# Will this change to a Trainium2 kernel pass its check?

The kernel runs 3 model parts in a row (dcn, ernie, nllbd) on the 8 cores of one Trainium2 chip. It is written with Tile and Bass and kept as a source tree under src/, which a build step joins into one file. The check builds it, runs it in the instruction-level simulator with the race detector on, and compares the outputs with a reference. The source before the change passes.

## The change

~~~diff
--- a/src/common/stream.py
+++ b/src/common/stream.py
@@ -1,6 +1,18 @@
 from concourse import mybir
 from src.common.spmd import span
 SLOT = 8 * 1024
+PIECE = 256
+def short(moves):
+    for dst, src in moves:
+        width = dst.shape[-1]
+        for at in range(0, width, PIECE):
+            cut = (slice(None),) * (len(dst.shape) - 1) + (slice(at, min(at + PIECE, width)),)
+            yield dst[cut], src[cut]
+def fetch(tc, engine, sem, moves, tiles):
+    moves = list(moves)
+    with tc.tile_critical(done={(sem, 16 * len(moves)): tiles}):
+        for dst, src in moves:
+            engine.dma_start(out=dst, in_=src).then_inc(sem, 16)
 class Load:
     def __init__(self, name, shape, parts, slots=1):
         self.name, self.shape, self.parts, self.slots = name, shape, parts, slots
@@ -22,14 +34,11 @@
         self.at[load.name] = at
         return self.tiles[load.name]
     def issue(self, load, tile):
-        sem = self.sems[self.at[load.name]]
-        with self.tc.tile_critical(done={(sem, 16 * len(load.parts)): [tile]}):
-            for view, source in load.parts:
-                self.engine.dma_start(out=view(tile), in_=source).then_inc(sem, 16)
-    def head(self, loads, load_of):
-        for i, load in enumerate(loads):
-            for view, source in load_of(i).parts:
-                self.engine.dma_start(out=view(self.tiles[load.name]), in_=source)
+        moves = short((view(tile), src) for view, src in load.parts)
+        fetch(self.tc, self.engine, self.sems[self.at[load.name]], moves, [tile])
+    def head(self, loads):
+        for load in loads:
+            self.issue(load, self.tiles[load.name])
     def follow(self, loads):
         self.loads += loads
         self.pump()
--- a/src/common/vectors.py
+++ b/src/common/vectors.py
@@ -1,15 +1,18 @@
 from concourse import mybir
+from src.common.stream import fetch
 BF16 = mybir.dt.bfloat16
 class Vectors:
     def __init__(self, k, name, items, engine):
         self.k, self.at, self.rows = k, {}, 0
         self.raw, self.tile = k.new(name + ".rows"), k.new(name + ".cols")
+        moves = []
         for key, views in items:
             self.at[key] = self.rows
             for v in views:
                 n = v.shape[0] // 128
-                engine.dma_start(out=self.raw[self.rows : self.rows + n, :], in_=v.rearrange("(n e) -> n e", e=128))
+                moves.append((self.raw[self.rows : self.rows + n, :], v.rearrange("(n e) -> n e", e=128)))
                 self.rows += n
+        fetch(k.tc, engine, k.tc.alloc_semaphore(name.replace(".", "_")), moves, [self.raw])
     def turn(self, bank):
         n = self.rows
         pt = self.k.arena.bank(bank, (128, n), BF16, name="vecT")
--- a/src/dcn/plan.py
+++ b/src/dcn/plan.py
@@ -9,18 +9,18 @@
     ("dcn.n2", (c.NEXT, 2, c.HALF), BF16, "dcn.load", "dcn.load"),
     ("dcn.vec.rows", (36, 128), BF16, "dcn.load", "dcn.load"),
     ("dcn.vec.cols", (128, 36), F32, "dcn.load", "dcn.d3"),
-    ("dcn.x0o", BLOCK, BF16, "dcn.load", "dcn.c2"),
-    ("dcn.x0p", BLOCK, BF16, "dcn.load", "dcn.c2"),
+    ("dcn.x0o", BLOCK, BF16, "dcn.load", "dcn.d2"),
+    ("dcn.x0p", BLOCK, BF16, "dcn.load", "dcn.d2"),
     ("dcn.x1o", BLOCK, BF16, "dcn.c0", "dcn.c1"),
     ("dcn.x1p", BLOCK, BF16, "dcn.load", "dcn.c1"),
-    ("dcn.x2o", BLOCK, BF16, "dcn.c1", "dcn.c2"),
-    ("dcn.x2p", BLOCK, BF16, "dcn.load", "dcn.c2"),
-    ("dcn.x3o", BLOCK, BF16, "dcn.c2", "dcn.d2"),
+    ("dcn.x2o", BLOCK, BF16, "dcn.c1", "dcn.d2"),
+    ("dcn.x2p", BLOCK, BF16, "dcn.load", "dcn.d2"),
+    ("dcn.x3o", BLOCK, BF16, "dcn.d2", "dcn.d2"),
     ("dcn.h1o", (128, 2 * c.KT, c.ROWS), BF16, "dcn.d1", "dcn.d2"),
     ("dcn.h1p", (128, 2 * c.KT, c.ROWS), BF16, "dcn.load", "dcn.d2"),
     ("dcn.h2o", BLOCK, BF16, "dcn.d2", "dcn.d3"),
     ("dcn.h2p", BLOCK, BF16, "dcn.load", "dcn.d3"),
-    ("dcn.tmp", (128, 2, c.ROWS), BF16, "dcn.load", "dcn.c2"),
+    ("dcn.tmp", (128, 2, c.ROWS), BF16, "dcn.load", "dcn.d2"),
     ("dcn.cen", BLOCK, BF16, "dcn.d2", "dcn.d3"),
     ("dcn.sq", BLOCK, BF16, "dcn.d2", "dcn.d2"),
     ("dcn.stat.o", (128, 2, c.ROWS), F32, "dcn.d2", "dcn.d3"),
@@ -42,5 +42,5 @@
     def d1(i):
         return Load(f"dcn.d1.{i}", shape, rows_own_first(core, w["d1"], c.HALF, slice(i * c.HALF, (i + 1) * c.HALF)))
     d2 = Load("dcn.d2", (4 * c.KT, c.HALF), rows_own_first(core, w["d2"], 2 * c.HALF, full), slots=2)
-    return [square("c0"), d1(0), square("c1"), d1(1), square("c2"), d2, square("d3")]
+    return [square("c0"), d1(0), d1(1), square("c1"), d2, square("c2"), square("d3")]
 
--- a/src/ernie/plan.py
+++ b/src/ernie/plan.py
@@ -6,15 +6,15 @@
 BOTH = (128, 2 * c.KT, c.TOK)
 QKV, ATTN = "ernie.qkv", "late.attn"
 BUFFERS = [
-    ("ernie.vec.rows", (16, 128), BF16, "dcn.load", "dcn.load"),
+    ("ernie.vec.rows", (16, 128), BF16, "dcn.load", "dcn.d3"),
     ("ernie.vec.cols", (128, 16), F32, "dcn.load", "late.mlp"),
-    ("ernie.tab.n", (c.TILE, 4, c.DIM // 2), BF16, "dcn.load", "dcn.load"),
-    ("ernie.tab.d", (c.TILE, 4, c.DIM), BF16, "dcn.load", "dcn.load"),
+    ("ernie.tab.n", (c.TILE, 4, c.DIM // 2), BF16, "dcn.load", "dcn.d3"),
+    ("ernie.tab.d", (c.TILE, 4, c.DIM), BF16, "dcn.load", "dcn.d3"),
     ("ernie.tab", (128, 2, c.TOK), BF16, "dcn.load", QKV),
     ("ernie.tabr", (128, 2, c.TOK), F32, QKV, QKV),
     ("ernie.turn", (128, 128), BF16, "dcn.load", QKV),
-    ("ernie.tq", (128, 2), F32, "dcn.load", "dcn.load"),
-    ("ernie.tk", (128, 4, c.KEYS), F32, "dcn.load", "dcn.load"),
+    ("ernie.tq", (128, 2), F32, "dcn.load", "dcn.d3"),
+    ("ernie.tk", (128, 4, c.KEYS), F32, "dcn.load", "dcn.d3"),
     ("ernie.mask", (128, 2, 4, c.KEYS), BF16, "dcn.load", ATTN),
     ("ernie.sq", BOTH, BF16, QKV, QKV),
     ("ernie.r", (128, c.TOK), F32, QKV, QKV),
--- a/src/ernie/tables.py
+++ b/src/ernie/tables.py
@@ -1,20 +1,23 @@
 import numpy as np
 from concourse import mybir
 from src.common.spmd import span
+from src.common.stream import fetch as fetch_group
 from src.common.vectors import Vectors
 from src.ernie import config as c
 F32, BF16 = mybir.dt.float32, mybir.dt.bfloat16
 ALU = mybir.AluOpType
 def fetch(k, core, engine):
-    n = k.new("ernie.tab.n")
-    for i, name in enumerate(("ernie_cos", "ernie_sin")):
-        for t in range(2):
-            engine.dma_start(out=n[:, 2 * i + t, :], in_=c.rows_of(k.ins[name], t * c.TILE, c.TILE, span(core.pair, 1)))
+    n, tq = k.new("ernie.tab.n"), k.new("ernie.tq")
+    moves = [
+        (n[:, 2 * i + t, :], c.rows_of(k.ins[name], t * c.TILE, c.TILE, span(core.pair, 1)))
+        for i, name in enumerate(("ernie_cos", "ernie_sin"))
+        for t in range(2)
+    ]
     rows = np.arange(c.HEADS * c.ROWS) % c.ROWS * c.STRIDE
     places = rows[None, :, None] + c.ROWS * c.STRIDE * np.arange(2) + np.arange(4)[:, None, None]
     table = k.nc.inline_tensor(places.astype(np.float32))
-    tq = k.new("ernie.tq")
-    engine.dma_start(out=tq[:], in_=table[span(core.pair, 1)].rearrange("o n e -> (o n) e"))
+    moves.append((tq[:], table[span(core.pair, 1)].rearrange("o n e -> (o n) e")))
+    fetch_group(k.tc, engine, k.tc.alloc_semaphore("ernie_tables"), moves, [n, tq])
     own, other = core.halves(c.HALF)
     items = [(n, [k.ins["ernie_" + n][span(own, c.HALF)], k.ins["ernie_" + n][span(other, c.HALF)]]) for n in ("g_a", "g_m")]
     k.ernie_vec = Vectors(k, "ernie.vec", items, engine)
--- a/src/nllbd/memory.py
+++ b/src/nllbd/memory.py
@@ -1,10 +1,12 @@
 from concourse import mybir
+from src.common import stream
 from src.nllbd import config as c
 from src.nllbd import proj
 BF16 = mybir.dt.bfloat16
 def fetch(k, engine):
     n = k.new("nllbd.mem.n")
-    engine.dma_start(out=n[:], in_=k.ins["nllbd_mem"].rearrange("(t p) f -> p t f", p=128))
+    move = n[:], k.ins["nllbd_mem"].rearrange("(t p) f -> p t f", p=128)
+    stream.fetch(k.tc, engine, k.tc.alloc_semaphore("nllbd_mem"), [move], [n])
 def run(k, banks):
     nc, n, t = k.nc, k["nllbd.mem.n"], k.new("nllbd.mem.t")
     for i in range(c.KT):
--- a/src/nllbd/plan.py
+++ b/src/nllbd/plan.py
@@ -14,8 +14,8 @@
     ("nllbd.vec.rows", (ROWS, 128), BF16, "dcn.load", MEM),
     ("nllbd.vec.cols", (128, ROWS), F32, "dcn.load", RUN),
     ("nllbd.rows", (1, len(BIAS_ROWS), 128), BF16, "dcn.load", RUN),
-    ("nllbd.tq", (c.POS, 1), F32, "dcn.load", "dcn.load"),
-    ("nllbd.tk", (c.POS, c.POS), F32, "dcn.load", "dcn.load"),
+    ("nllbd.tq", (c.POS, 1), F32, "dcn.load", MEM),
+    ("nllbd.tk", (c.POS, c.POS), F32, "dcn.load", MEM),
     ("nllbd.mask", (c.POS, c.POS), BF16, "dcn.load", RUN),
     ("nllbd.mem.n", (128, c.MEM_TILES, 1024), BF16, "early.attn", MEM),
     ("nllbd.mem.t", (128, c.KT, c.MEM), BF16, MEM, MEM),
--- a/src/nllbd/tables.py
+++ b/src/nllbd/tables.py
@@ -1,5 +1,6 @@
 import numpy as np
 from concourse import mybir
+from src.common.stream import fetch as fetch_group
 from src.common.vectors import Vectors
 from src.nllbd import config as c
 from src.nllbd import plan
@@ -7,12 +8,12 @@
 def fetch(k, engine):
     items = [(n, [k.ins["nllbd_" + n]]) for n in plan.NORMS + plan.OWN]
     k.nllbd_vec = Vectors(k, "nllbd.vec", items, engine)
-    rows = k.new("nllbd.rows")
-    for i, n in enumerate(plan.BIAS_ROWS):
-        engine.dma_start(out=rows[:, i, :], in_=k.ins["nllbd_" + n].rearrange("(o n) -> o n", o=1))
+    rows, tq = k.new("nllbd.rows"), k.new("nllbd.tq")
+    moves = [(rows[:, i, :], k.ins["nllbd_" + n].rearrange("(o n) -> o n", o=1)) for i, n in enumerate(plan.BIAS_ROWS)]
     places = 2 * np.arange(c.PART)[None, :] + np.arange(2)[:, None]
     table = k.nc.inline_tensor(places.astype(np.float32).reshape(c.POS, 1))
-    engine.dma_start(out=k.new("nllbd.tq")[:], in_=table[:, :])
+    moves.append((tq[:], table[:, :]))
+    fetch_group(k.tc, engine, k.tc.alloc_semaphore("nllbd_tables"), moves, [rows, tq])
 def mask(k):
     tk, m = k.new("nllbd.tk"), k.new("nllbd.mask")
     k.nc.gpsimd.iota(tk[:], pattern=[[1, 2], [2, c.PART]], base=0, channel_multiplier=0, allow_small_or_imprecise_dtypes=True)
--- a/src/schedule.py
+++ b/src/schedule.py
@@ -23,7 +23,7 @@
 BF16 = mybir.dt.bfloat16
 ET = mybir.EngineType
 STAGES = [
-    *("dcn.load", "dcn.c0", "dcn.d1", "dcn.c1", "dcn.c2", "dcn.d2", "dcn.d3", "ernie.qkv"),
+    *("dcn.load", "dcn.c0", "dcn.d1", "dcn.c1", "dcn.d2", "dcn.d3", "ernie.qkv"),
     *("early.attn", "early.mlp", "nllbd.mem", "nllbd.run", "late.attn", "late.mlp"),
 ]
 BESIDE = {
@@ -39,7 +39,7 @@
     return dcn_config.shards() | ernie_config.shards() | nllbd_config.shards()
 def loads(ins, core):
     return dcn_plan.loads(ins, core) + ernie_plan.loads(ins, core) + nllbd_plan.loads(ins, core)
-HEAD = 3
+HEAD = 10
 def run(tc, ins, outs):
     nc = tc.nc
     k = Kernel(tc, ins, outs)
@@ -54,13 +54,13 @@
         shared = [k[n][:] for n in landing] + [k.y0[:, :], k.y1[:, :]]
         x = load.tiles(k)
         k.stream = Stream(tc, k.arena.sbuf_pool, k.arena.where["ring"], RING, nc.sync)
-        head = dcn_plan.loads(ins, Fixed(0))[:HEAD]
+        head = loads(ins, Fixed(0))[:HEAD]
         for one in head:
             k.stream.take(one)
         for arm in tc.SwitchCoreId([ET.SP, ET.Activation], n=NODE):
             me = Fixed(arm.logical % 8)
             load.fetch(k, x, me, [nc.sync, nc.scalar])
-            k.stream.head(head, dcn_plan.loads(ins, me).__getitem__)
+            k.stream.head(loads(ins, me)[:HEAD])
         consts.build(k)
         k.exchange = stack.enter_context(Exchange(tc, sems=32, shared=shared))
         nc.scalar.preload_act_table_set(norms.TABLES)
@@ -69,17 +69,17 @@
 def stages(k, sync):
     nc, early, late = k.nc, ernie_config.EARLY, ernie_config.LATE
     load.turn(k)
-    k.stream.follow(loads(k.ins, sync)[HEAD:])
     k.dcn_vec.turn(6)
     k.dcn_vec.add("d3", "n", dcn_config.KT)
+    ernie_tables.fetch(k, Core(nc.scalar), nc.scalar)
     k.tmp = k.new("dcn.tmp")
     cross.layer(k, 0, [0, 1])
     deep.first(k, 0, [2, 3])
+    k.stream.follow(loads(k.ins, sync)[HEAD:])
+    deep.first(k, 1, [4, 5])
     cross.layer(k, 1, [0, 1])
-    deep.first(k, 1, [4, 5])
+    deep.second(k, 0, 2)
     cross.layer(k, 2, [0, 1])
-    ernie_tables.fetch(k, sync, nc.sync)
-    deep.second(k, 0, 2)
     norm.center(k, 6)
     deep.second(k, 1, 3)
     norm.variance(k, 7)
~~~

## Review

How are the slots, semaphores and the loads of Stream arranged in the stream file, and what did issue and head do before the change?

~~~text
$ cat -n src/common/stream.py | sed -n '1,80p'
1	from concourse import mybir
2	from src.common.spmd import span
3	SLOT = 8 * 1024
4	class Load:
5	    def __init__(self, name, shape, parts, slots=1):
6	        self.name, self.shape, self.parts, self.slots = name, shape, parts, slots
7	class Stream:
8	    def __init__(self, tc, pool, base, slots, engine):
9	        self.tc, self.pool, self.base, self.n, self.engine = tc, pool, base, slots, engine
10	        self.sems = [tc.alloc_semaphore(f"slot{i}") for i in range(slots)]
11	        self.loads, self.cursor = [], 0
12	        self.owner = [None] * slots
13	        self.tiles, self.at = {}, {}
14	    def take(self, load):
15	        at = self.cursor if self.cursor + load.slots <= self.n else 0
16	        if any(self.owner[at : at + load.slots]):
17	            return None
18	        self.owner[at : at + load.slots] = [load.name] * load.slots
19	        self.cursor = (at + load.slots) % self.n
20	        name, dtype = "w_" + load.name.replace(".", "_"), mybir.dt.bfloat16
21	        self.tiles[load.name] = self.pool.tile([128, *load.shape], dtype, name=name, offset=self.base + at * SLOT)
22	        self.at[load.name] = at
23	        return self.tiles[load.name]
24	    def issue(self, load, tile):
25	        sem = self.sems[self.at[load.name]]
26	        with self.tc.tile_critical(done={(sem, 16 * len(load.parts)): [tile]}):
27	            for view, source in load.parts:
28	                self.engine.dma_start(out=view(tile), in_=source).then_inc(sem, 16)
29	    def head(self, loads, load_of):
30	        for i, load in enumerate(loads):
31	            for view, source in load_of(i).parts:
32	                self.engine.dma_start(out=view(self.tiles[load.name]), in_=source)
33	    def follow(self, loads):
34	        self.loads += loads
35	        self.pump()
36	    def pump(self):
37	        while self.loads and (tile := self.take(self.loads[0])) is not None:
38	            self.issue(self.loads.pop(0), tile)
39	    def get(self, name):
40	        assert name in self.tiles, f"{name} is not loaded: the ring is too small or out of order"
41	        return self.tiles[name]
42	    def release(self, *names):
43	        for name in names:
44	            assert name in self.owner, name
45	            self.owner = [None if o == name else o for o in self.owner]
46	        self.pump()
47	def rows_own_first(core, w, half, cols):
48	    n = half // 128
49	    parts = []
50	    for i, start in enumerate(core.halves(half)):
51	        src = w[span(start, half), cols].rearrange("(k p) n -> p k n", p=128)
52	        parts.append((lambda t, i=i: t[:, i * n : (i + 1) * n, :], src))
53	    return parts
~~~

The lines show issue with one wait value of 16 per part on the semaphore of the first slot, and head with bare transfers. What does src/schedule.py set for RING, HEAD, the arms of SwitchCoreId and the stage order?

~~~text
$ cat -n src/schedule.py | sed -n '1,80p'
1	from contextlib import ExitStack
2	from concourse import mybir
3	from src.common import consts, norms
4	from src.common.arena import Arena
5	from src.common.exchange import Exchange
6	from src.common.kernel import Kernel
7	from src.common.routes import NODE
8	from src.common.spmd import Core, Fixed
9	from src.common.stream import SLOT, Stream
10	from src.dcn import config as dcn_config
11	from src.dcn import cross, deep, load, norm
12	from src.dcn import out as dcn_out
13	from src.dcn import plan as dcn_plan
14	from src.ernie import attention, mlp, oproj, qkv
15	from src.ernie import config as ernie_config
16	from src.ernie import out as ernie_out
17	from src.ernie import plan as ernie_plan
18	from src.ernie import tables as ernie_tables
19	from src.nllbd import config as nllbd_config
20	from src.nllbd import inputs, layer, memory
21	from src.nllbd import plan as nllbd_plan
22	from src.nllbd import tables as nllbd_tables
23	BF16 = mybir.dt.bfloat16
24	ET = mybir.EngineType
25	STAGES = [
26	    *("dcn.load", "dcn.c0", "dcn.d1", "dcn.c1", "dcn.c2", "dcn.d2", "dcn.d3", "ernie.qkv"),
27	    *("early.attn", "early.mlp", "nllbd.mem", "nllbd.run", "late.attn", "late.mlp"),
28	]
29	BESIDE = {
30	    "late.attn": {"early.attn", "early.mlp", "nllbd.mem", "nllbd.run"},
31	    "late.mlp": {"early.mlp", "nllbd.mem", "nllbd.run"},
32	}
33	RING = 15
34	def buffers():
35	    ring = [("ring", (128, RING * SLOT // 2), BF16, STAGES[0], STAGES[-1])]
36	    fixed = [(n, s, d, STAGES[0], STAGES[-1]) for n, s, d in consts.BUFFERS]
37	    return ring + fixed + dcn_plan.BUFFERS + ernie_plan.BUFFERS + nllbd_plan.BUFFERS
38	def shards():
39	    return dcn_config.shards() | ernie_config.shards() | nllbd_config.shards()
40	def loads(ins, core):
41	    return dcn_plan.loads(ins, core) + ernie_plan.loads(ins, core) + nllbd_plan.loads(ins, core)
42	HEAD = 3
43	def run(tc, ins, outs):
44	    nc = tc.nc
45	    k = Kernel(tc, ins, outs)
46	    with ExitStack() as stack:
47	        k.arena = Arena(tc, STAGES, buffers(), BESIDE)
48	        k.arena.open(stack)
49	        k.y0 = nc.dram_tensor("y0_rank0", [1024, 1024], BF16)
50	        k.y1 = nc.dram_tensor("y1_rank0", [768, 1024], BF16)
51	        landing = dcn_plan.SHARED + ernie_plan.SHARED + nllbd_plan.SHARED
52	        for name in landing:
53	            k.new(name)
54	        shared = [k[n][:] for n in landing] + [k.y0[:, :], k.y1[:, :]]
55	        x = load.tiles(k)
56	        k.stream = Stream(tc, k.arena.sbuf_pool, k.arena.where["ring"], RING, nc.sync)
57	        head = dcn_plan.loads(ins, Fixed(0))[:HEAD]
58	        for one in head:
59	            k.stream.take(one)
60	        for arm in tc.SwitchCoreId([ET.SP, ET.Activation], n=NODE):
61	            me = Fixed(arm.logical % 8)
62	            load.fetch(k, x, me, [nc.sync, nc.scalar])
63	            k.stream.head(head, dcn_plan.loads(ins, me).__getitem__)
64	        consts.build(k)
65	        k.exchange = stack.enter_context(Exchange(tc, sems=32, shared=shared))
66	        nc.scalar.preload_act_table_set(norms.TABLES)
67	        load.vectors(k, nc.scalar)
68	        stages(k, Core(nc.sync))
69	def stages(k, sync):
70	    nc, early, late = k.nc, ernie_config.EARLY, ernie_config.LATE
71	    load.turn(k)
72	    k.stream.follow(loads(k.ins, sync)[HEAD:])
73	    k.dcn_vec.turn(6)
74	    k.dcn_vec.add("d3", "n", dcn_config.KT)
75	    k.tmp = k.new("dcn.tmp")
76	    cross.layer(k, 0, [0, 1])
77	    deep.first(k, 0, [2, 3])
78	    cross.layer(k, 1, [0, 1])
79	    deep.first(k, 1, [4, 5])
80	    cross.layer(k, 2, [0, 1])
~~~

The schedule gives RING as 15, HEAD as 3, and a switch over cores with the head inside each arm. What shapes, slot counts and parts do the dcn loads have, and which buffers sit in which stages?

~~~text
$ cat -n src/dcn/plan.py | sed -n '1,45p'
1	from concourse import mybir
2	from src.common.stream import Load, rows_own_first
3	from src.dcn import config as c
4	F32, BF16 = mybir.dt.float32, mybir.dt.bfloat16
5	BLOCK = (128, c.KT, c.ROWS)
6	BUFFERS = [
7	    ("dcn.n0", (c.LEAD, 2, c.HALF), BF16, "dcn.load", "dcn.load"),
8	    ("dcn.n1", (c.NEXT, 2, c.HALF), BF16, "dcn.load", "dcn.load"),
9	    ("dcn.n2", (c.NEXT, 2, c.HALF), BF16, "dcn.load", "dcn.load"),
10	    ("dcn.vec.rows", (36, 128), BF16, "dcn.load", "dcn.load"),
11	    ("dcn.vec.cols", (128, 36), F32, "dcn.load", "dcn.d3"),
12	    ("dcn.x0o", BLOCK, BF16, "dcn.load", "dcn.c2"),
13	    ("dcn.x0p", BLOCK, BF16, "dcn.load", "dcn.c2"),
14	    ("dcn.x1o", BLOCK, BF16, "dcn.c0", "dcn.c1"),
15	    ("dcn.x1p", BLOCK, BF16, "dcn.load", "dcn.c1"),
16	    ("dcn.x2o", BLOCK, BF16, "dcn.c1", "dcn.c2"),
17	    ("dcn.x2p", BLOCK, BF16, "dcn.load", "dcn.c2"),
18	    ("dcn.x3o", BLOCK, BF16, "dcn.c2", "dcn.d2"),
19	    ("dcn.h1o", (128, 2 * c.KT, c.ROWS), BF16, "dcn.d1", "dcn.d2"),
20	    ("dcn.h1p", (128, 2 * c.KT, c.ROWS), BF16, "dcn.load", "dcn.d2"),
21	    ("dcn.h2o", BLOCK, BF16, "dcn.d2", "dcn.d3"),
22	    ("dcn.h2p", BLOCK, BF16, "dcn.load", "dcn.d3"),
23	    ("dcn.tmp", (128, 2, c.ROWS), BF16, "dcn.load", "dcn.c2"),
24	    ("dcn.cen", BLOCK, BF16, "dcn.d2", "dcn.d3"),
25	    ("dcn.sq", BLOCK, BF16, "dcn.d2", "dcn.d2"),
26	    ("dcn.stat.o", (128, 2, c.ROWS), F32, "dcn.d2", "dcn.d3"),
27	    ("dcn.stat.p", (128, 2, c.ROWS), F32, "dcn.load", "dcn.d3"),
28	    ("dcn.work", (128, 4, c.ROWS), F32, "dcn.d3", "dcn.d3"),
29	    ("dcn.small", (128, 4, c.ROWS), F32, "dcn.d3", "dcn.d3"),
30	    ("dcn.yo", BLOCK, BF16, "dcn.d3", "late.mlp"),
31	    ("dcn.yp", (128, c.KT, 2 * c.NEXT), BF16, "dcn.load", "ernie.qkv"),
32	    ("dcn.out0", (c.LEAD, c.HALF), BF16, "early.mlp", "early.mlp"),
33	    ("dcn.out1", (c.NEXT, c.HALF), BF16, "early.mlp", "early.mlp"),
34	    ("dcn.out2", (c.NEXT, c.HALF), BF16, "early.mlp", "early.mlp"),
35	]
36	SHARED = ["dcn.x1p", "dcn.x2p", "dcn.h1p", "dcn.h2p", "dcn.stat.p", "dcn.yp"]
37	def loads(ins, core):
38	    w = {n: ins[f"dcn_w_{n}"] for n in ("c0", "c1", "c2", "d1", "d2", "d3")}
39	    full, shape = slice(0, c.HALF), (2 * c.KT, c.HALF)
40	    def square(n):
41	        return Load("dcn." + n, shape, rows_own_first(core, w[n], c.HALF, full))
42	    def d1(i):
43	        return Load(f"dcn.d1.{i}", shape, rows_own_first(core, w["d1"], c.HALF, slice(i * c.HALF, (i + 1) * c.HALF)))
44	    d2 = Load("dcn.d2", (4 * c.KT, c.HALF), rows_own_first(core, w["d2"], 2 * c.HALF, full), slots=2)
45	    return [square("c0"), d1(0), square("c1"), d1(1), square("c2"), d2, square("d3")]
~~~

The dcn plan gives slots=2 for d2 alone among the dcn loads. Which loads of ernie follow the dcn loads, and where do its buffers live?

~~~text
$ cat -n src/ernie/plan.py | sed -n '1,80p'
1	from concourse import mybir
2	from src.common.stream import Load, rows_own_first
3	from src.common.spmd import span
4	from src.ernie import config as c
5	F32, BF16 = mybir.dt.float32, mybir.dt.bfloat16
6	BOTH = (128, 2 * c.KT, c.TOK)
7	QKV, ATTN = "ernie.qkv", "late.attn"
8	BUFFERS = [
9	    ("ernie.vec.rows", (16, 128), BF16, "dcn.load", "dcn.load"),
10	    ("ernie.vec.cols", (128, 16), F32, "dcn.load", "late.mlp"),
11	    ("ernie.tab.n", (c.TILE, 4, c.DIM // 2), BF16, "dcn.load", "dcn.load"),
12	    ("ernie.tab.d", (c.TILE, 4, c.DIM), BF16, "dcn.load", "dcn.load"),
13	    ("ernie.tab", (128, 2, c.TOK), BF16, "dcn.load", QKV),
14	    ("ernie.tabr", (128, 2, c.TOK), F32, QKV, QKV),
15	    ("ernie.turn", (128, 128), BF16, "dcn.load", QKV),
16	    ("ernie.tq", (128, 2), F32, "dcn.load", "dcn.load"),
17	    ("ernie.tk", (128, 4, c.KEYS), F32, "dcn.load", "dcn.load"),
18	    ("ernie.mask", (128, 2, 4, c.KEYS), BF16, "dcn.load", ATTN),
19	    ("ernie.sq", BOTH, BF16, QKV, QKV),
20	    ("ernie.r", (128, c.TOK), F32, QKV, QKV),
21	    ("ernie.gx", BOTH, BF16, QKV, QKV),
22	    ("ernie.kv", (128, 2, c.TOK), BF16, QKV, QKV),
23	    ("ernie.qs", (128, 2, 2, c.TOK), BF16, QKV, QKV),
24	    ("ernie.rope", (128, 2, 2, 2, c.TOK), BF16, QKV, QKV),
25	    ("ernie.kvall", (128, 4, 2, c.TOK), BF16, "dcn.load", ATTN),
26	    ("ernie.vt", (128, c.KEY_TILES, 4, c.KEYS), BF16, QKV, QKV),
27	    ("ernie.v", (128, c.KEY_TILES, c.DIM), BF16, QKV, ATTN),
28	    ("ernie.q", (128, c.UNITS, c.HEADS, c.ROWS), BF16, QKV, ATTN),
29	    ("ernie.st", (128, c.UNITS, 3), F32, QKV, ATTN),
30	    ("ernie.tops", (128, c.UNITS, 2, 2), F32, QKV, ATTN),
31	]
32	SHARED = ["ernie.kvall"]
33	def part_buffers(part):
34	    n, tiles, name = part.n, part.units[0] // 2 + 1, part.name
35	    block, both = (128, c.KT, n), (128, 2 * c.KT, n)
36	    attn, rest = name + ".attn", name + ".mlp"
37	    own = [
38	        ("p", (128, 3, tiles, 128), BF16, attn, attn),
39	        ("pt", (128, 2, tiles, 128), BF16, attn, attn),
40	        ("mo", (128, c.HEADS, n), BF16, attn, rest),
41	        ("x1", block, F32, rest, rest),
42	        ("x1o", block, BF16, rest, rest),
43	        ("gx", both, BF16, rest, rest),
44	        ("sq", both, BF16, rest, rest),
45	        ("r", (128, n), F32, rest, rest),
46	        ("act", (128, 3, part.group, n), BF16, rest, rest),
47	        ("hid", (128, c.MT, n), BF16, rest, rest),
48	        ("part", block, BF16, rest, rest),
49	        ("yo", block, BF16, rest, rest),
50	        *((f"out{i}", (rows, c.HALF), BF16, rest, rest) for i, rows in enumerate(part.tiles)),
51	    ]
52	    landing = [("mp", (128, c.HEADS, n), BF16), ("x1p", block, BF16), ("pp", block, BF16)]
53	    own += [(s, shape, d, "dcn.load", rest) for s, shape, d in landing]
54	    return [(f"{name}.{s}", *spec) for s, *spec in own]
55	BUFFERS += part_buffers(c.EARLY) + part_buffers(c.LATE)
56	SHARED += [f"{p.name}.{s}" for p in (c.EARLY, c.LATE) for s in ("mp", "x1p", "pp")]
57	def loads(ins, core):
58	    w = {n: ins[f"ernie_w_{n}"] for n in ("q", "k", "v", "o", "gate", "up", "down")}
59	    cut = c.HALF
60	    def cols(n, i, width=cut):
61	        return rows_own_first(core, w[n], c.HALF, slice(i * width, (i + 1) * width))
62	    both = [
63	        (lambda t, view=view, i=i: view(t[:, :, i * c.DIM : (i + 1) * c.DIM]), src)
64	        for i, n in enumerate(("k", "v"))
65	        for view, src in cols(n, 0, c.DIM)
66	    ]
67	    out = [Load("ernie.kv", (8, 2 * c.DIM), both)]
68	    out += [Load(f"ernie.q.{i}", (8, cut), cols("q", i)) for i in range(2)]
69	    out += [Load("ernie.o", (16, cut), rows_own_first(core, w["o"], 1024, slice(0, cut)), slots=2)]
70	    for i in range(c.HIDDEN // cut):
71	        out += [Load(f"ernie.{n}.{i}", (8, cut), cols(n, i)) for n in ("gate", "up")]
72	    own, other = core.halves(c.HALF)
73	    for i in range(3):
74	        rows = w["down"][i * 512 : (i + 1) * 512, :]
75	        parts = [
76	            (lambda t, h=h: t[:, :, h * cut : (h + 1) * cut], rows[:, span(at, cut)].rearrange("(k p) n -> p k n", p=128))
77	            for h, at in enumerate((own, other))
78	        ]
79	        out.append(Load(f"ernie.down.{i}", (4, 2 * cut), parts))
80	    return out
~~~

How does the arena place buffers by stage, and what does it make of a buffer whose first and last stage are given?

~~~text
$ cat -n src/common/arena.py | sed -n '1,42p'
1	from concourse import bass, mybir
2	LIMIT = 207 * 1024
3	BANKS = 8
4	BANK_BYTES = 2048
5	def _size(shape, dtype):
6	    n = mybir.dt.size(dtype)
7	    for d in shape[1:]:
8	        n *= d
9	    return -(-n // 64) * 64
10	class Arena:
11	    def __init__(self, tc, stages, buffers, beside):
12	        self.tc, self.where, self.specs, self.when = tc, {}, {}, {}
13	        place = {name: i for i, name in enumerate(stages)}
14	        for name, shape, dtype, first, last in buffers:
15	            assert name not in self.specs, name
16	            self.specs[name] = (shape, dtype)
17	            used = set(stages[place[first] : place[last] + 1])
18	            self.when[name] = used, used.union(*(beside.get(s, ()) for s in used))
19	        self._place()
20	    def _meet(self, a, b):
21	        (a, near_a), (b, near_b) = self.when[a], self.when[b]
22	        return bool(a & near_b or b & near_a)
23	    def _place(self):
24	        size = {n: _size(*spec) for n, spec in self.specs.items()}
25	        for name in sorted(size, key=lambda n: (-size[n], n)):
26	            at = 0
27	            for lo, hi in sorted((self.where[o], self.where[o] + size[o]) for o in self.where if self._meet(o, name)):
28	                if at + size[name] <= lo:
29	                    break
30	                at = max(at, hi)
31	            self.where[name] = at
32	        self.top = max(self.where[n] + size[n] for n in size)
33	        assert self.top <= LIMIT, f"SBUF plan needs {self.top} bytes per partition: {sorted((-s, n) for n, s in size.items())[:50]}"
34	    def open(self, stack):
35	        self.sbuf_pool = stack.enter_context(self.tc.tile_pool(name="arena", bufs=1))
36	        self.psum_pool = stack.enter_context(self.tc.tile_pool(name="banks", bufs=1, space=bass.MemoryType.PSUM))
37	    def sb(self, name):
38	        shape, dtype = self.specs[name]
39	        return self.sbuf_pool.tile(list(shape), dtype, name=name.replace(".", "_"), offset=self.where[name])
40	    def bank(self, index, shape, dtype=mybir.dt.float32, name="acc"):
41	        assert _size(shape, dtype) <= BANK_BYTES and index < BANKS, (index, shape)
42	        return self.psum_pool.tile(list(shape), dtype, name=name, offset=index * BANK_BYTES)
~~~

The arena places by size over stages that meet. What does cross.layer take, write, send and release?

~~~text
$ cat -n src/dcn/cross.py | sed -n '1,18p'
1	from concourse import mybir
2	from src.common.matmul import Accumulators, project
3	from src.dcn import config as c
4	ALU = mybir.AluOpType
5	def layer(k, i, banks):
6	    nc, v = k.nc, k.dcn_vec
7	    first, xo, xp = k["dcn.x0o"], k[f"dcn.x{i}o"], k[f"dcn.x{i}p"]
8	    w = k.stream.get(f"dcn.c{i}")
9	    acc = Accumulators(k, banks, c.ROWS, c.KT)
10	    project(k, acc, range(c.KT), [(w, 0, xo, c.KT), (w, c.KT, xp, c.KT)])
11	    out = k.new(f"dcn.x{i + 1}o")
12	    for m in range(c.KT):
13	        tmp = k.tmp[:, m % 2, :]
14	        nc.vector.scalar_tensor_tensor(tmp, acc(m), v.col(f"c{i}", m), first[:, m, :], op0=ALU.add, op1=ALU.mult)
15	        nc.vector.tensor_tensor(out[:, m, :], tmp, xo[:, m, :], op=ALU.add)
16	    k.stream.release(f"dcn.c{i}")
17	    if i < 2:
18	        k.exchange.swap([(k[f"dcn.x{i + 1}p"][:], out[:])])
~~~

Which tiles, banks and loads do deep.first, deep.second and deep.third use?

~~~text
$ cat -n src/dcn/deep.py | sed -n '1,34p'
1	from concourse import mybir
2	from src.common.matmul import Accumulators, project
3	from src.dcn import config as c
4	ACT = mybir.ActivationFunctionType
5	def _relu(k, acc, out, at, n, bias):
6	    for m in range(n):
7	        k.nc.scalar.activation(out[:, at + m, :], acc(m), ACT.Relu, bias=k.dcn_vec.col(bias, at + m))
8	def first(k, i, banks):
9	    out = k["dcn.h1o"] if i else k.new("dcn.h1o")
10	    w = k.stream.get(f"dcn.d1.{i}")
11	    acc = Accumulators(k, banks, c.ROWS, c.KT)
12	    project(k, acc, range(c.KT), [(w, 0, k["dcn.x0o"], c.KT), (w, c.KT, k["dcn.x0p"], c.KT)])
13	    _relu(k, acc, out, i * c.KT, c.KT, "d1")
14	    k.stream.release(f"dcn.d1.{i}")
15	    at = slice(i * c.KT, (i + 1) * c.KT)
16	    k.exchange.swap([(k["dcn.h1p"][:, at], out[:, at])])
17	def second(k, i, bank):
18	    out = k["dcn.h2o"] if i else k.new("dcn.h2o")
19	    n = c.KT // 2
20	    w, peer = k.stream.get("dcn.d2"), k["dcn.h1p"]
21	    acc = Accumulators(k, [bank], c.ROWS, n)
22	    parts = [(w, 0, k["dcn.h1o"], 8), (w, 8, peer, 4), (w, 12, peer[:, 4:], 4)]
23	    project(k, acc, range(n), parts, column=i * n)
24	    _relu(k, acc, out, i * n, n, "d2")
25	    if i:
26	        k.stream.release("dcn.d2")
27	    at = slice(i * n, (i + 1) * n)
28	    k.exchange.swap([(k["dcn.h2p"][:, at], out[:, at])])
29	def third(k, banks):
30	    w, peer = k.stream.get("dcn.d3"), k["dcn.h2p"]
31	    acc = Accumulators(k, banks, 512, c.KT, used=c.ROWS)
32	    project(k, acc, range(c.KT), [(w, 0, k["dcn.h2o"], 4), (w, 4, peer, 2), (w, 6, peer[:, 2:], 2)])
33	    k.stream.release("dcn.d3")
34	    return acc
~~~

Where does the library define tile_critical, SwitchCoreId and the done argument?

~~~text
$ grep -rnE 'def tile_critical|def SwitchCoreId|def alloc_semaphore|def switch_core|def _?critical|done:|done=' lib/concourse
(library or docs, not printed)
~~~

The grep pointed to lib/concourse/tile.py line 2623 for SwitchCoreId. What does SwitchCoreId at line 2623 do with tiles and critical sections written inside an arm?

~~~text
$ cat -n lib/concourse/tile.py | sed -n '2623,2702p'
(library or docs, not printed)
~~~

The SwitchCoreId text says tile_critical works inside an arm (with alike=, which this switch does not pass, an arm may hold no section) and that, where the arms join, every semaphore lane is raised to the highest value any arm gave it. Which pages in docs/ treat done semaphores, tile_critical and thresholds?

~~~text
$ grep -rnE 'tile_critical|done=|DMA ring|descriptors? (limit|per)|outstanding' docs
(library or docs, not printed)
~~~

The grep pointed to docs/trainium-docs/programming-models/02-tile.md lines 118 to 160. What does the page require of a section with done?

~~~text
$ cat -n docs/trainium-docs/programming-models/02-tile.md | sed -n '114,172p'
(library or docs, not printed)
~~~

The page says of sections with done that the listed values are relative to the start of the section, which lets several sections use one semaphore, in loops and If arms too; and that an increment, unless it comes from another core, is held back until the count of the section before it has been reached. Hazards to trace: slot semaphore counts, arena overlaps after c2 goes, semaphore supply, ring order. Which tiles does norm read and in which stage, above all dcn.x3o, dcn.sq and dcn.cen?

~~~text
$ cat -n src/dcn/norm.py | sed -n '1,40p'
1	from concourse import mybir
2	from src.common import norms
3	from src.dcn import config as c
4	ALU = mybir.AluOpType
5	ACT = mybir.ActivationFunctionType
6	def _over_blocks(ap):
7	    return ap.rearrange("p (o r) -> p o r", o=1).broadcast_to([128, c.KT, c.ROWS])
8	def center(k, bank):
9	    nc, x = k.nc, k["dcn.x3o"]
10	    stat, cen, sq = k.new("dcn.stat.o"), k.new("dcn.cen"), k.new("dcn.sq")
11	    ps = norms.column_sums(k, bank, [x[:]], c.ROWS)
12	    nc.scalar.activation(stat[:, 0, :], ps[:], ACT.Identity, scale=1.0 / c.HALF)
13	    nc.vector.tensor_tensor(cen[:], x[:], _over_blocks(stat[:, 0, :]), op=ALU.subtract)
14	    nc.vector.tensor_tensor(sq[:], cen[:], cen[:], op=ALU.mult)
15	def variance(k, bank):
16	    stat = k["dcn.stat.o"]
17	    ps = norms.column_sums(k, bank, [k["dcn.sq"][:]], c.ROWS)
18	    k.nc.scalar.activation(stat[:, 1, :], ps[:], ACT.Identity, scale=1.0 / c.HALF)
19	    k.exchange.swap([(k["dcn.stat.p"][:], stat[:])])
20	def finish(k):
21	    nc, v = k.nc, k.dcn_vec
22	    own, peer, w = k["dcn.stat.o"], k["dcn.stat.p"], k.new("dcn.small")
23	    shift, var, rstd, add = (w[:, i, :] for i in range(4))
24	    nc.vector.tensor_tensor(shift, own[:, 0, :], peer[:, 0, :], op=ALU.subtract)
25	    nc.vector.tensor_tensor(var, own[:, 1, :], peer[:, 1, :], op=ALU.add)
26	    nc.vector.tensor_scalar(shift, shift, 0.5, None, op0=ALU.mult)
27	    nc.vector.tensor_tensor(add, shift, shift, op=ALU.mult)
28	    nc.vector.scalar_tensor_tensor(var, var, 0.5, add, op0=ALU.mult, op1=ALU.add)
29	    norms.rstd(k, rstd, var, c.EPS)
30	    nc.vector.tensor_tensor(add, shift, rstd, op=ALU.mult)
31	    t = k.new("dcn.work")
32	    nc.vector.tensor_tensor(t[:], k["dcn.cen"][:], _over_blocks(rstd), op=ALU.mult)
33	    nc.vector.tensor_tensor(t[:], t[:], _over_blocks(add), op=ALU.add)
34	    for m in range(c.KT):
35	        nc.vector.tensor_scalar(t[:, m, :], t[:, m, :], v.col("g", m), v.col("d3", m), op0=ALU.mult, op1=ALU.add)
36	def output(k, acc):
37	    out, t = k.new("dcn.yo"), k["dcn.work"]
38	    for m in range(c.KT):
39	        k.nc.vector.tensor_tensor(out[:, m, :], acc(m), t[:, m, :], op=ALU.add)
40	    k.exchange.swap([(k["dcn.yp"][:, m, :], out[:, m, c.LEAD :]) for m in range(c.KT)])
~~~

norm.center reads dcn.x3o in stage d2. The supply of semaphores stays open. The arena body was read, its full sum was not made.

## Verdict

1. The change puts input transfers into sections with done, starts ten loads per core arm, cuts them into pieces of 256, reorders the deep and cross layers, and drops stage dcn.c2.
2. Counts: fetch adds 16 per move and lists 16 * len(moves). 02-tile.md lines 147 and 157 count from a section's entry, allow a shared semaphore in If arms, and hold an increment of the same core until the section before has reached its count. Closed.
3. Head: tile.py lines 2646 to 2660 allow sections in arms, here without alike=, and bring semaphore lanes to their maximum at the join. Closed.
4. Ring: the ten loads take 9 + 2 = 11 slots (d2 takes two), below RING 15. Every later ernie load has one or two slots in unchanged order, and release in cross.py line 16 and deep.py lines 14, 26, 33 follows the matmuls. A cycle is unlikely.
5. Arena: x0o, x0p, x2o, x2p and tmp now reach dcn.d2, where cross.layer 2 runs; x3o is read in norm.center in dcn.d2. The ernie rows and tables reach dcn.d3. arena.py lines 27 to 30 keep them apart. Closed.
6. PSUM: second uses banks 2 and 3 after first has traced its reads; pool tiles are ordered by Tile, likely.
7. Open: the supply for six more semaphores, and the full arena sum, which likely stays below 207 KiB. The semaphore supply weighs most and likely holds.

Forecast: passes.

## The check

~~~text
tile_stack_dcn_ernie_nllbd.py: 37 modules, 1347 lines
Relative error of output 0 in the simulator: 3.791e-03
Relative error of output 1 in the simulator: 4.898e-03
Relative error of output 2 in the simulator: 5.917e-03
1 passed
~~~

## What the pass rests on

The check passed, so the semaphores and the arena sum that were left open hold. The safety rests on fetch naming the count of the last move for its tiles. How should the kernel fail when the tiles are listed one move earlier while the section's full count stays listed?

In fetch, the value 16 * len(moves) guards each loaded tile until the last piece has landed. In a section of two or more moves the patch keeps that value with no tiles, so the section's count stays true, and lists the tiles one move earlier; in a section of one move both keys are equal and the tiles stay at the full count. The moves of a section are not ordered among themselves, so a reader's wait listed one move earlier can be met by different pieces' increments, and one piece may still be in flight when the matmul or transpose reads the tile. The race detector should name a semaphore race, or else a data race.

~~~diff
--- a/src/common/stream.py
+++ b/src/common/stream.py
@@ -10,7 +10,7 @@
             yield dst[cut], src[cut]
 def fetch(tc, engine, sem, moves, tiles):
     moves = list(moves)
-    with tc.tile_critical(done={(sem, 16 * len(moves)): tiles}):
+    with tc.tile_critical(done={(sem, 16 * len(moves)): [], (sem, 16 * max(1, len(moves) - 1)): tiles}):
         for dst, src in moves:
             engine.dma_start(out=dst, in_=src).then_inc(sem, 16)
 class Load:
~~~

The build should succeed and the run on 8 cores should fail with SemaphoreRace on a semaphore of fetch, likely dcn_vec or slot0, because the early wait can be met by different increments.

~~~text
tile_stack_dcn_ernie_nllbd.py: 37 modules, 1347 lines
E   concourse.bass_interp.WorkerRaceCondition: Worker process crashed during simulation: 1 (exit code 1), 2 (exit code 1), 4 (exit code 1), 5 (exit code 1), 6 (exit code 1), 7 (exit code 1), 8 (exit code 1)
E   Worker 1 raised bass_rust.SemaphoreRace: PE (I-22765) waits for semaphore $148 dcn_vec >= 112, which can be met by Activation (I-11158) (incremented it to 16), Activation (I-11159) (incremented it to 32), Activation (I-11160) (incremented it to 48), Activation (I-11161) (incremented it to 64), Activation (I-11162) (incremented it to 80), Activation (I-11163) (incremented it to 96), Activation (I-11164) (incremented it to 112) and also by Activation (I-11159) (incremented it to 32), Activation (I-11160) (incremented it to 48), Activation (I-11161) (incremented it to 64), Activation (I-11162) (incremented it to 80), Activation (I-11163) (incremented it to 96), Activation (I-11164) (incremented it to 112), Activation (I-11165) (incremented it to 128): on hardware the wait may pass after either.
E   (The other workers' errors are in this exception's `raised`, and on stderr.)
1 failed
~~~

## Why

In src/common/stream.py, fetch adds 16 per move and lists its tiles at 16 * len(moves), so the reader of dcn.vec.rows waits for all eight transfers on semaphore dcn_vec, a value of 128. That version passed. The break kept the full count without tiles and, in sections of two or more moves, listed the tiles one move earlier. PE then waited for dcn_vec >= 112, which two different sets of seven Activation increments could meet, and worker 1 raised SemaphoreRace. That run bears out the count on dcn_vec; the runs do not isolate the ring order, the longer buffer stages, the reordered layers or the other semaphores.

In these runs, sections that listed their tiles at the count of all their transfers, as Stream.issue did before the change, passed, and listing tiles one transfer short failed with a semaphore race.

Read before the verdict: src/common/stream.py:1-80, src/schedule.py:1-80, src/dcn/plan.py:1-45, src/ernie/plan.py:1-80, src/common/arena.py:1-42, src/dcn/cross.py:1-18, src/dcn/deep.py:1-34, lib/concourse/tile.py:2623-2702, docs/trainium-docs/programming-models/02-tile.md:114-172, src/dcn/norm.py:1-40.
